# Will this change to a Trainium2 kernel pass its check?

The kernel runs 3 model parts in a row (gte, moonl, ernie) on the 8 cores of one Trainium2 chip. It is written with Tile and Bass and kept as a source tree under src/, which a build step joins into one file. The check builds it, runs it in the instruction-level simulator with the race detector on, and compares the outputs with a reference. The source before the change passes.

## The change

~~~diff
--- a/src/common/arena.py
+++ b/src/common/arena.py
@@ -4,7 +4,7 @@
 CONST, CONST_END = 16 * KB, 21 * KB
 LAND, LAND_END = 21 * KB, 58 * KB
 ACTS, ACTS_END = 58 * KB, 97 * KB
-W0, W1, W2, W3, END = 97 * KB, 142 * KB, 154 * KB, 186 * KB, 223 * KB + 512
+W0, W1, W2, W3, END = 97 * KB, 125 * KB, 137 * KB, 171 * KB, 223 * KB + 512
 BANK = 512
 def place(nc, plan):
     return SimpleNamespace(**{n: nc.alloc_sbuf_tensor_at(n, list(shape), dtype, offset=off) for n, (off, shape, dtype) in plan.items()})
--- a/src/common/exchange.py
+++ b/src/common/exchange.py
@@ -14,6 +14,12 @@
         peer = get_hbm_peer(arm.pa)
         k.nc.gpsimd.remote_dma(dst, src, remote_sem=arrived, local_sem=sent, pid=peer.peer_pid, routing_id=peer.peer_routing_id,
                                dma_engine_mask=peer.peer_dma_mask)
+def to_die(k, dst, src, x, arrived, sent):
+    for arm in k.nc.gpsimd.switch_core_id(n=ARMS):
+        peer = PhysicalAddress.from_phys(logical_to_physical_core_id(arm.logical ^ x))
+        mask = get_dma_mask_from_physical(arm.pa.phys, peer.phys)
+        assert mask == 0xFFFF, (arm.logical, x, mask)
+        k.nc.gpsimd.remote_dma(dst, src, remote_sem=arrived, local_sem=sent, pid=peer.pnc, routing_id=peer.rid, dma_engine_mask=mask)
 def route_to_first(arm):
     first = PhysicalAddress.from_phys(logical_to_physical_core_id(arm.logical - arm.logical % 8))
     return first, get_dma_mask_from_physical(arm.pa.phys, first.phys)
--- a/src/common/mlp.py
+++ b/src/common/mlp.py
@@ -1,39 +1,58 @@
 from src.common.isa import ALU
+SLOTS = 4
+def bank(k, cfg, b, g, j):
+    n = SLOTS * cfg.TOK
+    return k.bank.f32(b, n, rows=(0, cfg.TILES[cfg.GROUPS[g][0]][1]), at=j * n)
+def whole(k, cfg, b, g):
+    return k.bank.f32(b, len(cfg.GROUPS[g]) * SLOTS * cfg.TOK, rows=(0, cfg.TILES[cfg.GROUPS[g][0]][1]))
 def up_pe(k, cfg, xp, wg, wu, g, g0):
     pe, s = k.nc.tensor, k.s
-    tiles = cfg.GROUPS[g]
     if g >= 2:
         pe.wait_ge(s.hd, g0 + g - 1)
-    for w, bank, sem in ((wg, g % 2, s.gt), (wu, 2 + g % 2, s.up)):
-        ps = k.bank.f32(bank, len(tiles) * 2 * cfg.TOK).rearrange("p (j s n) -> p j s n", j=len(tiles), s=2)
-        for j, m in enumerate(tiles):
+    for w, b, sem in ((wg, g % 2, s.gt), (wu, 2 + g % 2, s.up)):
+        for j, f in enumerate(cfg.GROUPS[g]):
+            first, n = cfg.TILES[f]
+            out = bank(k, cfg, b, g, j).rearrange("p (s n) -> p s n", s=SLOTS)
             for t in range(cfg.KT):
-                last = pe.matmul(ps[:, j], w[:, t, m * 128 : (m + 1) * 128], xp[:, :, t, :], start=t == 0, stop=t == cfg.KT - 1)
+                last = pe.matmul(out, w[:, t, first : first + n], xp[:, :, t, :], start=t == 0, stop=t == cfg.KT - 1)
         last.then_inc(sem, 1)
 def up_act(k, cfg, buf, g, g0):
     act, s = k.nc.scalar, k.s
-    n = len(cfg.GROUPS[g]) * 2 * cfg.TOK
+    src = whole(k, cfg, g % 2, g)
     act.wait_ge(s.gt, g0 + g + 1)
     if g >= 2:
         act.wait_ge(s.hd, g0 + g - 1)
-    act.activation(buf[:, g % 2, :n], k.bank.f32(g % 2, n), cfg.FUNC).then_inc(s.ga, 1)
+    act.activation(buf[: src.shape[0], g % 2, : src.shape[1]], src, cfg.FUNC).then_inc(s.ga, 1)
 def up_dve(k, cfg, buf, hid, g, g0):
     dve, s = k.nc.vector, k.s
-    tiles = cfg.GROUPS[g]
-    n = len(tiles) * 2 * cfg.TOK
+    src, tiles = whole(k, cfg, 2 + g % 2, g), cfg.GROUPS[g]
     dve.wait_ge(s.up, g0 + g + 1)
     dve.wait_ge(s.ga, g0 + g + 1)
-    out = hid[:, tiles[0] : tiles[-1] + 1, :].rearrange("p m n -> p (m n)")
-    dve.tensor_tensor(out, buf[:, g % 2, :n], k.bank.f32(2 + g % 2, n), op=ALU.mult).then_inc(s.hd, 1)
-def down_pe(k, cfg, hid, wd, slot, bank, g0):
+    out = hid[: src.shape[0], tiles[0] : tiles[-1] + 1, :].rearrange("p m n -> p (m n)")
+    dve.tensor_tensor(out, buf[: src.shape[0], g % 2, : src.shape[1]], src, op=ALU.mult).then_inc(s.hd, 1)
+def down_pe(k, cfg, hid, wd, slot, g0):
     pe, s = k.nc.tensor, k.s
-    ps = k.bank.f32(bank, cfg.KT * cfg.TOK)
+    ps = k.bank.f32(4 + slot, cfg.KT * cfg.TOK)
     for g, tiles in enumerate(cfg.GROUPS):
-        if slot:
+        if slot == 1:
             pe.wait_ge(s.hd, g0 + g + 1)
         for f in tiles:
+            n = cfg.TILES[f][1]
             for m in range(cfg.KT):
-                last = pe.matmul(ps[:, m * cfg.TOK : (m + 1) * cfg.TOK], wd[:, f, m * 128 : (m + 1) * 128],
-                                 hid[:, f, slot * cfg.TOK : (slot + 1) * cfg.TOK], start=f == 0 and m == 0, stop=f == cfg.FT - 1 and m == cfg.KT - 1)
+                last = pe.matmul(ps[:, m * cfg.TOK : (m + 1) * cfg.TOK], wd[:n, f, m * 128 : (m + 1) * 128], hid[:n, f, slot * cfg.TOK : (slot + 1) * cfg.TOK],
+                                 start=f == 0 and m == 0, stop=f == len(cfg.TILES) - 1 and m == cfg.KT - 1)
     last.then_inc(s.dn, 1)
+def parts_act(k, cfg, part, d0, p0):
+    act, s = k.nc.scalar, k.s
+    for x in range(1, SLOTS):
+        act.wait_ge(s.dn, d0 + x)
+        act.copy(part[:, x - 1], k.bank.f32(4 + x, cfg.KT * cfg.TOK)).then_inc(s.pt, 1)
+def sum_dve(k, x, recv, u, arrived, u0):
+    dve, s = k.nc.vector, k.s
+    dve.wait_ge(arrived, 16 * (SLOTS - 1))
+    for j in range(SLOTS - 1):
+        if j:
+            dve.wait_ge(s.su, u0 + j)
+        dve.tensor_tensor(u, u if j else x, recv[:, j], op=ALU.add).then_inc(s.su, 1)
+    dve.wait_ge(s.su, u0 + SLOTS - 1)
 
--- a/src/common/shards.py
+++ b/src/common/shards.py
@@ -1,5 +1,6 @@
 PAIR = ("core_a", "core_b")
 HALF = "hbm"
+DIE = ("core_b", "hbm")
 CORE = ("core_a", "core_b", "hbm")
 def spec():
     out = {}
@@ -7,9 +8,9 @@
         out[f"gte_w_{n}"] = (None, PAIR)
         out[f"gte_b_{n}"] = (PAIR,)
     for layer in ("gte", "moonl"):
-        out[f"{layer}_w_gate"] = (None, HALF)
-        out[f"{layer}_w_up"] = (None, HALF)
-        out[f"{layer}_w_down"] = (HALF, None)
+        out[f"{layer}_w_gate"] = (None, DIE)
+        out[f"{layer}_w_up"] = (None, DIE)
+        out[f"{layer}_w_down"] = (DIE, None)
     for n in ("q", "k", "v"):
         out[f"ernie_w_{n}"] = (None, HALF)
     out["ernie_w_o"] = (HALF, None)
--- a/src/ernie/loads.py
+++ b/src/ernie/loads.py
@@ -9,14 +9,15 @@
     return cache(k, "kc", k.e.kc, "ernie_k_past")
 def values(k):
     return cache(k, "vc", k.e.vc, "ernie_v_past")
-def proj(k):
+def small(k):
     e = k.e
-    small = pieces("ewk", e.ewk[:], by_row(k, "ernie_w_k"), 8) + pieces("ewv", e.ewv[:], by_row(k, "ernie_w_v"), 8)
-    return small + pieces("ewq", e.ewq[:], by_row(k, "ernie_w_q"), 2)
+    return pieces("ewk", e.ewk[:], by_row(k, "ernie_w_k"), 8) + pieces("ewv", e.ewv[:], by_row(k, "ernie_w_v"), 8) + pieces("ewd", e.ewd[:], by_row(k, "ernie_w_down"), 3)
+def queries(k):
+    return pieces("ewq", k.e.ewq[:], by_row(k, "ernie_w_q"), 2)
 def out_w(k):
     return pieces("ewo", k.e.ewo[:], by_row(k, "ernie_w_o"), 2)
-def mlp_w(k):
-    e = k.e
-    up = pieces("ewg", e.ewg[:], by_row(k, "ernie_w_gate"), 4) + pieces("ewu", e.ewu[:], by_row(k, "ernie_w_up"), 4)
-    return up + pieces("ewd", e.ewd[:], by_row(k, "ernie_w_down"), 3)
+def gate_w(k):
+    return pieces("ewg", k.e.ewg[:], by_row(k, "ernie_w_gate"), 4)
+def up_w(k):
+    return pieces("ewu", k.e.ewu[:], by_row(k, "ernie_w_up"), 4)
 
--- a/src/ernie/plan.py
+++ b/src/ernie/plan.py
@@ -1,12 +1,13 @@
-from src.common.arena import ACTS_END, END, KB, W0, W1, W3, stack
+from src.common.arena import END, KB, W0, W1, W2, W3, stack
 from src.common.isa import BF, F32, P
 from src.moonl import plan as moonl
 LATER = moonl.KEEP["latA"][0]
 KEEP = {**stack(LATER, LATER + 2 * KB, ("h2R", (24, 1024), BF)), **stack(LATER + 2 * KB, LATER + 5 * KB, ("parts", (P, 8, 192), BF)), **stack(LATER + 5 * KB, LATER + 6 * KB, ("x2A", (P, 8, 24), F32))}
-CACHE = stack(W3, END, ("kc", (P, 6, 11, 128), BF), ("vc", (P, 6, 11, 128), BF))
-TURNED = stack(moonl.ACT_END, ACTS_END, ("kT", (P, 66, 128), BF))
-PROJ = {**stack(W1, W1 + 16 * KB, ("ewq", (P, 8, 1024), BF)), **stack(W1 + 38 * KB, W3, ("ewk", (P, 8, 128), BF), ("ewv", (P, 8, 128), BF))}
-MLP = stack(W0, W1, ("ewo", (P, 8, 1024), BF), ("ewg", (P, 8, 384), BF), ("ewu", (P, 8, 384), BF), ("ewd", (P, 3, 1024), BF))
+CACHE = stack(W3, W3 + 34 * KB, ("kc", (P, 6, 11, 128), BF), ("vc", (P, 6, 11, 128), BF))
+TURNED = stack(W0, W1, ("kT", (P, 66, 128), BF), ("ewg", (P, 8, 384), BF))
+PROJ = stack(W3 + 34 * KB, END, ("ewq", (P, 8, 1024), BF))
+SMALL = stack(W2 + 22 * KB + 512, W3, ("ewk", (P, 8, 128), BF), ("ewv", (P, 8, 128), BF), ("ewd", (P, 3, 1024), BF))
+MLP = stack(W2, W3, ("ewo", (P, 8, 1024), BF), ("ewu", (P, 8, 384), BF))
 PARTNER = stack(moonl.BASE, moonl.ACT["x2"][0], ("x6", (P, 2, 8, 3), BF), ("xoR", (P, 8, 3), F32))
 ACTS = stack(
     moonl.ACT["x2"][0], moonl.ACT["mact"][0],
@@ -16,5 +17,5 @@
     ("eact", (P, 72), F32), ("ehid", (P, 3, 24), BF), ("epart", (P, 192), BF), ("yT", (P, 8, 24), BF),
 )
 ROWS = {**stack(moonl.ACT["mhid"][0], moonl.ACT["mpart"][0], ("erows", (24, 1024), BF)), **stack(moonl.ACT["mact"][0] + 2 * KB, moonl.ACT["mhid"][0], ("hrow", (3, 1024), BF))}
-PLAN = {**KEEP, **CACHE, **TURNED, **PROJ, **MLP, **PARTNER, **ACTS, **ROWS}
+PLAN = {**KEEP, **CACHE, **TURNED, **PROJ, **SMALL, **MLP, **PARTNER, **ACTS, **ROWS}
 
--- a/src/gte/config.py
+++ b/src/gte/config.py
@@ -4,11 +4,12 @@
 KT = D // 128
 TOK = 80
 HALF_TOK = 40
-FT = 12
-GROUPS = [(0, 1, 2), (3, 4, 5), (6, 7, 8), (9, 10, 11)]
+FF = 768
+HIDDEN = [(128 * f, 128) for f in range(6)]
+GROUPS = [(f,) for f in range(6)]
 FUNC = ACT.Gelu_apprx_tanh
 EPS = 1e-5
 SCALE = 0.125
 TILES = ((0, 1, 2), (3, 4), (5, 6, 7))
-CFG = SimpleNamespace(KT=KT, TOK=TOK, FT=FT, GROUPS=GROUPS, FUNC=FUNC)
+CFG = SimpleNamespace(KT=KT, TOK=TOK, TILES=HIDDEN, GROUPS=GROUPS, FUNC=FUNC)
 
--- a/src/gte/loads.py
+++ b/src/gte/loads.py
@@ -17,9 +17,9 @@
     out += [load("gwo", g.woB[64 * x : 64 * x + 64], wo[128:192, x::2]) for x in range(2)]
     return out
 def gate_w(k):
-    return pieces("gwg", k.g.wg[:], by_row(k, "gte_w_gate"), 1)
+    return pieces("gwg", k.g.wg[:], by_row(k, "gte_w_gate"), 3)
 def up_w(k):
-    return pieces("gwu", k.g.wu[:], by_row(k, "gte_w_up"), 1)
+    return pieces("gwu", k.g.wu[:], by_row(k, "gte_w_up"), 3)
 def down_w(k):
     return pieces("gwd", k.g.wd[:], by_row(k, "gte_w_down"), 2)
 
--- a/src/gte/mlp.py
+++ b/src/gte/mlp.py
@@ -1,7 +1,6 @@
 from src.common import exchange, mlp, norms, warm
 from src.common.consts import col
 from src.common.exchange import GOT
-from src.common.isa import ALU
 from src.common.stream import landed
 from src.gte.config import CFG
 from src.gte.oproj import sums
@@ -12,39 +11,37 @@
     pe.wait_ge(s.no, 1)
     pe.wait_ge(s.nz, 2)
     pe.wait_ge(s.nr, 1)
-    pe.wait_ge(s.xx1, GOT)
+    pe.wait_ge(s.xx1, 3 * GOT)
     landed(k, pe, "gwg")
     landed(k, pe, "gwu")
-    for j in range(4):
+    for j in range(6):
         mlp.up_pe(k, CFG, g.x1T[:], g.wg, g.wu, j, 0)
     landed(k, pe, "gwd")
-    mlp.down_pe(k, CFG, g.hid, g.wd, 1, 4, 0)
-    mlp.down_pe(k, CFG, g.hid, g.wd, 0, 5, 0)
-    norms.ln_pe(k, 1, 0, g.zb[:], g.sq[:], sums(k, 6), 7)
-    warm.keep(k, 6, 7)
+    for slot in (1, 2, 3, 0):
+        mlp.down_pe(k, CFG, g.hid, g.wd, slot, 0)
+    norms.ln_pe(k, 1, 0, g.zb[:], g.sq[:], sums(k, 0), 1)
+    warm.keep(k, 6, 1)
 def act(k):
     act, g, s = k.nc.scalar, k.g, k.s
     act.preload_act_table(CFG.FUNC)
-    for j in range(4):
+    for j in range(6):
         mlp.up_act(k, CFG, g.act, j, 0)
     act.preload_act_table_set(norms.TABLES)
-    act.wait_ge(s.dn, 1)
-    act.copy(g.part[:], k.bank.f32(4, 480)).then_inc(s.pt, 1)
-    norms.ln_act(k, 1, 0, g.c[:], g.sq[:], g.rs[:], sums(k, 6), k.c.eps[:, 0:1])
+    mlp.parts_act(k, CFG, g.part, 0, 0)
+    norms.ln_act(k, 1, 0, g.c[:], g.sq[:], g.rs[:], sums(k, 0), k.c.eps[:, 0:1])
 def dve(k):
     dve, g, s = k.nc.vector, k.g, k.s
-    for j in range(4):
+    for j in range(6):
         mlp.up_dve(k, CFG, g.act, g.hid, j, 0)
     dve.wait_ge(s.no, 2)
-    dve.wait_ge(s.xp1, GOT)
-    dve.tensor_tensor(g.u[:], g.x1[:].rearrange("p t n -> p (t n)"), g.psum[:], op=ALU.add).then_inc(s.su, 1)
-    dve.wait_ge(s.su, 1)
-    dve.wait_ge(s.dn, 2)
-    norms.ln_dve_sum(k, 1, tiles(k.bank.f32(5, 480)), tiles(g.u[:]), g.zb[:], g.z[:])
-    norms.ln_dve(k, 1, 0, g.z[:], g.c[:], g.xg[:], g.rs[:], sums(k, 6), col(k, "gte_b_m"), (g.y0T[:],))
+    mlp.sum_dve(k, g.x1[:].rearrange("p t n -> p (t n)"), g.psum, g.u[:], s.xp1, 0)
+    dve.wait_ge(s.dn, 4)
+    norms.ln_dve_sum(k, 1, tiles(k.bank.f32(4, 480)), tiles(g.u[:]), g.zb[:], g.z[:])
+    norms.ln_dve(k, 1, 0, g.z[:], g.c[:], g.xg[:], g.rs[:], sums(k, 0), col(k, "gte_b_m"), (g.y0T[:],))
 def pool(k):
     g, s = k.g, k.s
-    k.nc.gpsimd.wait_ge(s.pt, 1)
-    exchange.to_partner(k, g.psum[:], g.part[:], s.xp1, s.s_part)
+    for x in range(1, 4):
+        k.nc.gpsimd.wait_ge(s.pt, x)
+        exchange.to_die(k, g.psum[:, x - 1], g.part[:, x - 1], x, s.xp1, s.s_part)
     norms.ln_pool(k, 1, 0, g.c[:], g.xg[:], col(k, "gte_g_m"))
 
--- a/src/gte/oproj.py
+++ b/src/gte/oproj.py
@@ -51,5 +51,6 @@
     g, s = k.g, k.s
     norms.ln_pool(k, 0, 0, g.c[:], g.xg[:], col(k, "gte_g_a"))
     k.nc.gpsimd.wait_ge(s.no, 1)
-    exchange.to_partner(k, g.x1T[:, 1], g.x1T[:, 0], s.xx1, s.s_x1)
+    for x in range(1, 4):
+        exchange.to_die(k, g.x1T[:, x], g.x1T[:, 0], x, s.xx1, s.s_x1)
 
--- a/src/gte/plan.py
+++ b/src/gte/plan.py
@@ -1,9 +1,8 @@
 from src.common.arena import ACTS, ACTS_END, KB, LAND, W0, W1, W2, W3, stack
 from src.common.isa import BF, F32, P
 KEEP = stack(LAND, LAND + 16 * KB, ("land0", (80, 8, 768), BF), ("recv", (40, 8, 192), BF))
-MLP = stack(W0, W1, ("wg", (P, 6, 1536), BF), ("wu", (P, 6, 1536), BF))
+MLP = stack(W0, W1, ("wg", (P, 6, 768), BF), ("wu", (P, 6, 768), BF), ("wd", (P, 6, 768), BF))
 WO = stack(W1, W2, ("woA", (P, 4, 768), BF), ("woB", (P, 2, 768), BF))
-WD = stack(W3 - 18 * KB, W3, ("wd", (P, 12, 768), BF))
 IN = stack(
     W2, W3,
     ("x", (P, 5, 768), BF), ("cs", (P, 2, 5, 32), BF), ("cs4", (P, 5, 2, 128), BF), ("wq", (P, 6, 192), BF), ("wk", (P, 6, 192), BF), ("wv", (P, 6, 192), BF),
@@ -18,8 +17,8 @@
 ACT = stack(
     ACTS + 1920, ACTS_END - 3 * KB,
     ("y0T", (P, 6, 80), BF), ("rows", (80, 768), BF), ("zb", (P, 6, 80), BF), ("z", (P, 6, 80), F32), ("c", (P, 6, 80), F32), ("xg", (P, 6, 80), F32), ("sq", (P, 6, 80), BF),
-    ("rs", (P, 80), F32), ("x1", (P, 6, 80), F32), ("x1T", (P, 2, 6, 80), BF), ("act", (P, 2, 480), F32), ("hid", (P, 12, 160), BF), ("part", (P, 480), BF),
-    ("psum", (P, 480), BF), ("u", (P, 480), F32), ("mT", (P, 6, 80), BF),
+    ("rs", (P, 80), F32), ("x1", (P, 6, 80), F32), ("x1T", (P, 4, 6, 80), BF), ("act", (P, 2, 320), F32), ("hid", (P, 6, 320), BF), ("part", (P, 3, 480), BF),
+    ("psum", (P, 3, 480), BF), ("u", (P, 480), F32), ("mT", (P, 6, 80), BF),
 )
-PLAN = {**KEEP, **MLP, **WO, **WD, **IN, **ATT, **OWN, **ACT}
+PLAN = {**KEEP, **MLP, **WO, **IN, **ATT, **OWN, **ACT}
 
--- a/src/moonl/config.py
+++ b/src/moonl/config.py
@@ -1,10 +1,12 @@
 from types import SimpleNamespace
 from src.common.isa import ACT
-KT, TOK, FT = 8, 64, 11
-GROUPS = [(0, 1, 2, 3), (4, 5, 6, 7), (8, 9, 10)]
+KT, TOK = 8, 64
+FF = 704
+HIDDEN = [(128 * f, 128) for f in range(5)] + [(640, 64)]
+GROUPS = [(0, 1), (2, 3), (4,), (5,)]
 FUNC = ACT.Silu
 EPS = 1e-6
 SCALE = 0.132680694
 BLOCKS = 4
-CFG = SimpleNamespace(KT=KT, TOK=TOK, FT=FT, GROUPS=GROUPS, FUNC=FUNC)
+CFG = SimpleNamespace(KT=KT, TOK=TOK, TILES=HIDDEN, GROUPS=GROUPS, FUNC=FUNC)
 
--- a/src/moonl/loads.py
+++ b/src/moonl/loads.py
@@ -13,11 +13,9 @@
 def out_w(k):
     wo = k.ins["moonl_w_o"][:, :].rearrange("(h r x) d -> h x r d", h=2, r=8)
     return [x for pair in zip(*(pieces("mwo", k.m.mwo[64 * h : 64 * h + 64], wo[h], 4) for h in range(2))) for x in pair]
-def gate_w(k):
-    return pieces("mwg", k.m.mwg[:], by_row(k, "moonl_w_gate"), 1)
-def up_w(k):
-    return pieces("mwu", k.m.mwu[:], by_row(k, "moonl_w_up"), 1)
+def gate_up_w(k):
+    return pieces("mwg", k.m.mwg[:], by_row(k, "moonl_w_gate"), 2) + pieces("mwu", k.m.mwu[:], by_row(k, "moonl_w_up"), 2)
 def down_w(k):
-    m, src = k.m, by_row(k, "moonl_w_down")
-    return pieces("mwd", m.mwd[:, 0:4], src[:, 0:4], 2) + pieces("mwd", m.mwd[:, 4:11], src[:, 4:11], 2)
+    m, src = k.m, k.ins["moonl_w_down"]
+    return pieces("mwd", m.mwd[:, 0:5], src[0:640, :].rearrange("(t p) n -> p t n", p=128), 2) + [load("mwd", m.mwd[0:64, 5], src[640:704, :])]
 
--- a/src/moonl/mlp.py
+++ b/src/moonl/mlp.py
@@ -6,46 +6,41 @@
 def pe(k, between):
     pe, m, s = k.nc.tensor, k.m, k.s
     pe.wait_ge(s.no, 5)
-    pe.wait_ge(s.xx2, GOT)
+    pe.wait_ge(s.xx2, 3 * GOT)
     landed(k, pe, "mwg")
     landed(k, pe, "mwu")
-    for g in range(3):
-        mlp.up_pe(k, CFG, m.h2[:], m.mwg, m.mwu, g, 4)
+    for g in range(4):
+        mlp.up_pe(k, CFG, m.h2[:], m.mwg, m.mwu, g, 6)
     between(0)
     landed(k, pe, "mwd")
-    mlp.down_pe(k, CFG, m.mhid, m.mwd, 1, 4, 4)
+    for slot in (1, 2, 3, 0):
+        mlp.down_pe(k, CFG, m.mhid, m.mwd, slot, 6)
     between(1)
-    mlp.down_pe(k, CFG, m.mhid, m.mwd, 0, 5, 4)
-    between(2)
 def act(k, between):
     act, m, s = k.nc.scalar, k.m, k.s
     act.preload_act_table(CFG.FUNC)
-    for g in range(3):
-        mlp.up_act(k, CFG, m.mact, g, 4)
+    for g in range(4):
+        mlp.up_act(k, CFG, m.mact, g, 6)
     between(0)
     act.preload_act_table_set(norms.TABLES)
-    act.wait_ge(s.dn, 3)
-    act.copy(m.mpart[:], k.bank.f32(4, 512)).then_inc(s.pt, 1)
+    mlp.parts_act(k, CFG, m.mpart, 4, 3)
     between(1)
-    between(2)
 def dve(k, between):
     dve, m, s = k.nc.vector, k.m, k.s
     x6 = k.e.x6
-    for g in range(3):
-        mlp.up_dve(k, CFG, m.mact, m.mhid, g, 4)
+    for g in range(4):
+        mlp.up_dve(k, CFG, m.mact, m.mhid, g, 6)
     between(0)
+    mlp.sum_dve(k, m.x2[:].rearrange("p t n -> p (t n)"), m.mrecv, m.mu[:], s.xp2, 3)
+    dve.wait_ge(s.dn, 8)
+    first = lambda ap: ap.rearrange("p (t n) -> p t n", t=8)[:, :, 0:3]
+    dve.tensor_tensor(x6[:, 0], first(k.bank.f32(4, 512)), first(m.mu[:]), op=ALU.add).then_inc(s.y3, 1)
     between(1)
-    dve.wait_ge(s.xp2, GOT)
-    dve.tensor_tensor(m.mu[:], m.x2[:].rearrange("p t n -> p (t n)"), m.mrecv[:], op=ALU.add).then_inc(s.su, 1)
-    dve.wait_ge(s.su, 2)
-    dve.wait_ge(s.dn, 4)
-    first = lambda ap: ap.rearrange("p (t n) -> p t n", t=8)[:, :, 0:3]
-    dve.tensor_tensor(x6[:, 0], first(k.bank.f32(5, 512)), first(m.mu[:]), op=ALU.add).then_inc(s.y3, 1)
-    between(2)
-    dve.tensor_tensor(m.y1T[:].rearrange("p t n -> p (t n)"), k.bank.f32(5, 512), m.mu[:], op=ALU.add).then_inc(s.y1, 1)
+    dve.tensor_tensor(m.y1T[:].rearrange("p t n -> p (t n)"), k.bank.f32(4, 512), m.mu[:], op=ALU.add).then_inc(s.y1, 1)
 def pool(k):
-    k.nc.gpsimd.wait_ge(k.s.pt, 2)
-    exchange.to_partner(k, k.m.mrecv[:], k.m.mpart[:], k.s.xp2, k.s.s_mpart)
+    for x in range(1, 4):
+        k.nc.gpsimd.wait_ge(k.s.pt, 3 + x)
+        exchange.to_die(k, k.m.mrecv[:, x - 1], k.m.mpart[:, x - 1], x, k.s.xp2, k.s.s_mpart)
     k.nc.gpsimd.wait_ge(k.s.y3, 1)
     exchange.to_partner(k, k.e.x6[:, 1], k.e.x6[:, 0], k.s.xy, k.s.s_y)
 
--- a/src/moonl/oproj.py
+++ b/src/moonl/oproj.py
@@ -42,5 +42,6 @@
     rms_dve(k, 2, 1, m.xg2[:], m.rs2[:], m.h2[:, 0])
 def pool(k):
     k.nc.gpsimd.wait_ge(k.s.no, 5)
-    exchange.to_partner(k, k.m.h2[:, 1], k.m.h2[:, 0], k.s.xx2, k.s.s_h2)
+    for x in range(1, 4):
+        exchange.to_die(k, k.m.h2[:, x], k.m.h2[:, 0], x, k.s.xx2, k.s.s_h2)
 
--- a/src/moonl/plan.py
+++ b/src/moonl/plan.py
@@ -1,9 +1,9 @@
-from src.common.arena import ACTS, ACTS_END, END, KB, LAND, LAND_END, W0, W1, W2, W3, stack
+from src.common.arena import ACTS, ACTS_END, END, KB, LAND, LAND_END, W1, W2, W3, stack
 from src.common.isa import BF, F32, P
 KEEP = stack(LAND + 16 * KB, LAND_END, ("land1", (64, 8, 1024), BF), ("latA", (P, 8, 2, 64), BF), ("krA", (96, 8, 64), BF), ("qA", (96, 8, 128), BF))
-MLP = stack(W0, W1, ("mwg", (P, 8, 1408), BF), ("mwu", (P, 8, 1408), BF))
-OUT = stack(W1, W3, ("mwo", (P, 8, 1024), BF), ("mwd", (P, 11, 1024), BF))
-IN = stack(W3, END, ("wq9", (P, 9, 12, 128), BF), ("wkv", (P, 8, 288), BF), ("lift", (P, 2, 2, 128), BF), ("tab", (64, 2, 16), BF), ("tab8", (64, 2, 8, 16), BF))
+MLP = {**stack(W1, W2, ("mwd", (P, 6, 1024), BF)), **stack(W2, W3, ("mwg", (P, 8, 704), BF), ("mwu", (P, 8, 704), BF))}
+OUT = stack(W3 + 34 * KB, END, ("mwo", (P, 8, 1024), BF))
+IN = stack(W3, W3 + 34 * KB, ("wq9", (P, 9, 12, 128), BF), ("wkv", (P, 8, 288), BF), ("lift", (P, 2, 2, 128), BF), ("tab", (64, 2, 16), BF), ("tab8", (64, 2, 8, 16), BF))
 BASE = ACTS + 1920 + 960 + 1536
 ATT = stack(
     BASE, ACTS_END,
@@ -14,11 +14,11 @@
 )
 ACT = stack(
     BASE, ACTS_END,
-    ("mixR", (64, 8, 128), BF), ("x2", (P, 8, 64), F32), ("xg2", (P, 8, 64), F32), ("rs2", (P, 64), F32), ("h2", (P, 2, 8, 64), BF),
-    ("mact", (P, 2, 512), F32), ("mhid", (P, 11, 128), BF), ("mpart", (P, 512), BF), ("mrecv", (P, 512), BF), ("y1T", (P, 8, 64), BF),
+    ("mixR", (64, 8, 128), BF), ("x2", (P, 8, 64), F32), ("xg2", (P, 8, 64), F32), ("rs2", (P, 64), F32), ("h2", (P, 4, 8, 64), BF),
+    ("mact", (P, 2, 512), F32), ("mhid", (P, 6, 256), BF), ("mpart", (P, 3, 512), BF), ("mrecv", (P, 3, 512), BF), ("y1T", (P, 8, 64), BF),
 )
 LATE = {**stack(ACT["xg2"][0], ACT["rs2"][0], ("mu", (P, 512), F32)), **stack(ACT["mact"][0], ACT["mhid"][0], ("mrows", (64, 1024), BF)),
-        **stack(ACT["mpart"][0], ACT["y1T"][0], ("sq2", (P, 8, 64), BF), ("mixT", (P, 8, 64), BF))}
+        **stack(ACT["mpart"][0], ACT["mrecv"][0], ("sq2", (P, 8, 64), BF)), **stack(ACT["mrecv"][0], ACT["y1T"][0], ("mixT", (P, 8, 64), BF))}
 ACT_END = ACT["y1T"][0] + 1024
 PLAN = {**KEEP, **MLP, **OUT, **IN, **ATT, **ACT, **LATE}
 
--- a/src/moonl/proj.py
+++ b/src/moonl/proj.py
@@ -64,7 +64,7 @@
     rotate(dve, s.rq, 0, (m.qr[:, 0], m.qr[:, 1]), halves[:, :, 0], halves[:, :, 1], cos, sin, [m.mt[:, j] for j in range(4)])
 def pool(k):
     pool, m, s = k.nc.gpsimd, k.m, k.s
-    for sem, sends in ((s.s_mix, 2), (s.s_x1, 1), (s.s_part, 1)):
+    for sem, sends in ((s.s_mix, 2), (s.s_x1, 3), (s.s_part, 3)):
         pool.wait_ge(sem, sends * SENT)
     pool.wait_ge(s.lx, 1)
     exchange.to_all(k, m.krA[64:96], m.krT[64:96, :], s.xk, s.s_lat, "repeat", "R p f -> S p R f")
--- a/src/schedule.py
+++ b/src/schedule.py
@@ -29,16 +29,15 @@
 from src.moonl import rows as m_rows
 def loads(k):
     s, gate = k.s, stream.gate
-    gwu, gwd, mwu, mwd, kc = g_loads.up_w(k), g_loads.down_w(k), m_loads.up_w(k), m_loads.down_w(k), e_loads.keys(k)
-    items = g_loads.own(k) + m_loads.queries(k) + gwu[:4]
-    items += [gate(s.s_mix, 2 * SENT)] + gwu[4:] + gwd[:4]
-    items += [gate(s.s_x1, SENT)] + gwd[4:] + m_loads.latent(k) + m_loads.out_w(k) + mwd[:2]
-    items += [gate(s.s_part, SENT), gate(s.up, 4)] + m_loads.gate_w(k) + mwu[:2]
-    items += [gate(s.s_lat, 4 * SENT)] + mwu[2:] + mwd[2:] + [gate(s.vp, 4)] + kc[:2]
-    items += [gate(s.s_mmix, SENT)] + kc[2:]
-    items += [gate(s.s_h2, SENT)] + e_loads.values(k) + e_loads.proj(k)
-    items += [gate(s.s_mpart, SENT)] + e_loads.out_w(k)
-    items += [gate(s.s_y, SENT)] + e_loads.mlp_w(k)
+    mwo, values = m_loads.out_w(k), e_loads.values(k)
+    items = g_loads.own(k) + g_loads.up_w(k) + g_loads.down_w(k) + m_loads.queries(k)
+    items += [gate(s.s_mix, 2 * SENT)] + m_loads.latent(k) + mwo[:2]
+    items += [gate(s.s_x1, 3 * SENT)] + mwo[2:] + m_loads.gate_up_w(k)
+    items += [gate(s.s_part, 3 * SENT)] + m_loads.down_w(k) + e_loads.small(k) + [gate(s.dn, 4)] + e_loads.gate_w(k)
+    items += [gate(s.s_lat, 4 * SENT), gate(s.vp, 4)] + e_loads.keys(k) + values[:2]
+    items += [gate(s.s_mmix, SENT)] + values[2:]
+    items += [gate(s.s_h2, 3 * SENT)] + e_loads.queries(k)
+    items += [gate(s.up, 10)] + e_loads.out_w(k) + e_loads.up_w(k)
     return items
 def sp(k):
     nc, s = k.nc, k.s
@@ -95,7 +94,7 @@
     m_lift.pe(k)
     m_attn.pe(k, k.ma)
     m_oproj.pe(k)
-    m_mlp.pe(k, lambda g: [e_keys.pe(k, n) for n in range(3 * g, 3 * g + 3)])
+    m_mlp.pe(k, lambda x: [e_keys.pe(k, n) for n in (range(4), range(4, 9))[x]])
     e_qkv.pe(k)
     e_attn.pe(k)
     m_rows.pe(k)
@@ -116,7 +115,7 @@
     m_lift.act(k)
     attention.act(k, k.ma)
     m_oproj.act(k)
-    m_mlp.act(k, lambda g: [e_keys.take(k, n) for n in range(3 * g, 3 * g + 3) if n % 2])
+    m_mlp.act(k, lambda x: [e_keys.take(k, n) for n in ((1, 3), (5, 7))[x]])
     e_qkv.act(k)
     e_attn.act(k)
     e_oproj.act(k)
@@ -136,7 +135,7 @@
     m_lift.dve(k)
     attention.dve(k, k.ma)
     m_oproj.dve(k)
-    m_mlp.dve(k, lambda g: [e_keys.take(k, n) for n in range(3 * g, 3 * g + 3) if n % 2 == 0])
+    m_mlp.dve(k, lambda x: [e_keys.take(k, n) for n in ((0, 2), (4, 6, 8))[x]])
     e_qkv.dve(k)
     e_attn.dve(k)
     m_rows.dve(k)
~~~

## Review

The change moves arenas, replaces the partner exchange of x1T, h2 and the parts by a four-core exchange and rewrites the load order. Which files does src/ hold, so that the places of waits and memory can be found?

~~~text
$ wc -l src/*
    1 src/NAME
  206 src/build.py
   27 src/common/arena.py
   70 src/common/attention.py
   50 src/common/consts.py
   29 src/common/exchange.py
    9 src/common/isa.py
   38 src/common/mlp.py
   61 src/common/norms.py
   19 src/common/params.py
    9 src/common/rope.py
   19 src/common/sems.py
   19 src/common/shards.py
   30 src/common/stream.py
    4 src/common/warm.py
   67 src/ernie/attn.py
    7 src/ernie/config.py
   22 src/ernie/keys.py
   21 src/ernie/loads.py
   71 src/ernie/mlp.py
   60 src/ernie/oproj.py
   19 src/ernie/plan.py
   44 src/ernie/qkv.py
   48 src/gte/attn.py
   13 src/gte/config.py
   24 src/gte/loads.py
   49 src/gte/mlp.py
   54 src/gte/oproj.py
   24 src/gte/plan.py
   90 src/gte/qkv.py
   16 src/gte/rows.py
   81 src/gte/turn.py
    6 src/main.py
   48 src/moonl/attn.py
    9 src/moonl/config.py
   34 src/moonl/inp.py
   47 src/moonl/lift.py
   22 src/moonl/loads.py
   50 src/moonl/mlp.py
   45 src/moonl/oproj.py
   23 src/moonl/plan.py
   76 src/moonl/proj.py
   11 src/moonl/reorder.py
   16 src/moonl/rows.py
  163 src/schedule.py
 1851 total
~~~

The listing gave 45 or so files, with src/schedule.py at 163 lines as the place of the orders. Which instructions does each engine run, in which order, and which queue issues the loads?

~~~text
$ cat -n src/schedule.py | sed -n '28,107p'
28	from src.moonl import reorder as m_reorder
29	from src.moonl import rows as m_rows
30	def loads(k):
31	    s, gate = k.s, stream.gate
32	    gwu, gwd, mwu, mwd, kc = g_loads.up_w(k), g_loads.down_w(k), m_loads.up_w(k), m_loads.down_w(k), e_loads.keys(k)
33	    items = g_loads.own(k) + m_loads.queries(k) + gwu[:4]
34	    items += [gate(s.s_mix, 2 * SENT)] + gwu[4:] + gwd[:4]
35	    items += [gate(s.s_x1, SENT)] + gwd[4:] + m_loads.latent(k) + m_loads.out_w(k) + mwd[:2]
36	    items += [gate(s.s_part, SENT), gate(s.up, 4)] + m_loads.gate_w(k) + mwu[:2]
37	    items += [gate(s.s_lat, 4 * SENT)] + mwu[2:] + mwd[2:] + [gate(s.vp, 4)] + kc[:2]
38	    items += [gate(s.s_mmix, SENT)] + kc[2:]
39	    items += [gate(s.s_h2, SENT)] + e_loads.values(k) + e_loads.proj(k)
40	    items += [gate(s.s_mpart, SENT)] + e_loads.out_w(k)
41	    items += [gate(s.s_y, SENT)] + e_loads.mlp_w(k)
42	    return items
43	def sp(k):
44	    nc, s = k.nc, k.s
45	    first = g_loads.inputs(k) + g_loads.out_w(k) + g_loads.gate_w(k)
46	    stream.issue(k, first, window=sems.RING)
47	    k.pid = nc.sync.partition_id()
48	    rest = loads(k)
49	    k.at = stream.places(first + rest)
50	    stream.issue(k, rest, len(first))
51	    for arrived, n, done in ((s.l0, 2, s.done0), (s.l1, 4, s.done1)):
52	        nc.sync.wait_ge(s.rw, n)
53	        nc.sync.wait_ge(arrived, FIRST_GOT)
54	        nc.sync.nop().then_inc(done, 1)
55	def pool(k):
56	    nc, s = k.nc, k.s
57	    consts.pool(k)
58	    g_qkv.pool_zeros(k)
59	    g_turn.pool(k)
60	    g_qkv.pool(k)
61	    exchange.hello(k)
62	    consts.pool_loads(k)
63	    attention.pool(k, k.ga)
64	    g_attn.pool(k)
65	    g_oproj.pool(k)
66	    m_reorder.pool(k)
67	    g_mlp.pool(k)
68	    m_inp.pool(k)
69	    m_proj.pool(k)
70	    m_lift.pool(k)
71	    g_rows.pool(k)
72	    attention.pool(k, k.ma)
73	    e_mlp.clear(k)
74	    m_attn.pool(k)
75	    m_oproj.pool(k)
76	    m_mlp.pool(k)
77	    m_rows.pool(k)
78	    e_oproj.pool(k)
79	    e_mlp.pool(k)
80	    nc.gpsimd.wait_ge(s.sent, 7 * SENT)
81	def pe(k):
82	    k.pid_pe = k.nc.tensor.partition_id()
83	    k.nc.tensor.wait_ge(k.s.ones, 1)
84	    warm.keep(k, 4, 7)
85	    g_turn.pe(k)
86	    g_qkv.pe(k)
87	    g_attn.pe(k, k.ga)
88	    g_turn.pe_own(k)
89	    params.pe(k)
90	    g_oproj.pe(k)
91	    g_mlp.pe(k)
92	    m_inp.pe(k)
93	    m_proj.pe(k)
94	    g_rows.pe(k)
95	    m_lift.pe(k)
96	    m_attn.pe(k, k.ma)
97	    m_oproj.pe(k)
98	    m_mlp.pe(k, lambda g: [e_keys.pe(k, n) for n in range(3 * g, 3 * g + 3)])
99	    e_qkv.pe(k)
100	    e_attn.pe(k)
101	    m_rows.pe(k)
102	    e_oproj.pe(k)
103	    e_mlp.pe(k)
104	    e_mlp.finish_pe(k)
105	def act(k):
106	    consts.act_loads(k)
107	    k.nc.scalar.preload_act_table_set("natural_log_exp_and_others")
~~~

The file listing gave src/schedule.py; its remaining lines hold the other engines. What order do the scalar and vector engines follow?

~~~text
$ cat -n src/schedule.py | sed -n '108,163p'
108	    g_turn.act(k)
109	    g_qkv.act(k)
110	    attention.act(k, k.ga)
111	    g_turn.act_own(k)
112	    g_oproj.act(k)
113	    g_mlp.act(k)
114	    m_inp.act(k)
115	    m_proj.act(k)
116	    m_lift.act(k)
117	    attention.act(k, k.ma)
118	    m_oproj.act(k)
119	    m_mlp.act(k, lambda g: [e_keys.take(k, n) for n in range(3 * g, 3 * g + 3) if n % 2])
120	    e_qkv.act(k)
121	    e_attn.act(k)
122	    e_oproj.act(k)
123	    e_mlp.act(k)
124	    e_mlp.finish_act(k)
125	def dve(k):
126	    k.pid_dve = k.nc.vector.partition_id()
127	    g_turn.dve(k)
128	    g_qkv.dve(k)
129	    attention.dve(k, k.ga)
130	    params.dve(k)
131	    g_oproj.dve(k)
132	    g_mlp.dve(k)
133	    m_inp.dve(k)
134	    m_proj.dve(k)
135	    g_rows.dve(k)
136	    m_lift.dve(k)
137	    attention.dve(k, k.ma)
138	    m_oproj.dve(k)
139	    m_mlp.dve(k, lambda g: [e_keys.take(k, n) for n in range(3 * g, 3 * g + 3) if n % 2 == 0])
140	    e_qkv.dve(k)
141	    e_attn.dve(k)
142	    m_rows.dve(k)
143	    e_oproj.dve(k)
144	    e_mlp.dve(k)
145	    e_mlp.finish_dve(k)
146	def run(tc, ins, outs):
147	    nc = tc.nc
148	    k = SimpleNamespace(tc=tc, nc=nc, ins=ins, outs=outs, s=sems.make(tc), bank=arena.Banks(nc), tables=consts.tables(nc))
149	    k.c, k.g, k.m, k.e = (arena.place(nc, p) for p in (consts.PLAN, g_plan.PLAN, m_plan.PLAN, e_plan.PLAN))
150	    s = k.s
151	    k.ga, k.ma = g_attn.describe(k), m_attn.describe(k)
152	    placed = [t[:] for part in (k.c, k.g, k.m, k.e) for t in vars(part).values()] + [k.bank.all[:]]
153	    rows = {s.done0: k.g.land0[:], s.done1: k.m.land1[:]}
154	    done = {(sem, 1): [t] for sem, t in rows.items()} | {(s.done2, 2): [t for t in placed if all(t.tensor.name != r.tensor.name for r in rows.values())]}
155	    with tc.tile_critical(name="layers", done=done):
156	        for program in (sp, pool, pe, act, dve):
157	            program(k)
158	    out = outs[0][:, :].rearrange("(j r) d -> j r d", r=8)
159	    with tc.If(k.pid == 0):
160	        nc.sync.dma_start(out[16:80], k.g.land0[0:64])
161	        nc.sync.dma_start(out[0:16], k.g.land0[64:80])
162	        nc.sync.dma_start(outs[1][:, :].rearrange("(i r) d -> i r d", r=8), k.m.land1[:])
163	    nc.scalar.dma_start(outs[2][:, :], k.e.erows[:])
~~~

The file listing gave src/common/arena.py at 27 lines. How do stack and place put tiles, and is overflow refused?

~~~text
$ cat -n src/common/arena.py | sed -n '1,27p'
1	from types import SimpleNamespace
2	from src.common.isa import BF, F32, P
3	KB = 1024
4	CONST, CONST_END = 16 * KB, 21 * KB
5	LAND, LAND_END = 21 * KB, 58 * KB
6	ACTS, ACTS_END = 58 * KB, 97 * KB
7	W0, W1, W2, W3, END = 97 * KB, 142 * KB, 154 * KB, 186 * KB, 223 * KB + 512
8	BANK = 512
9	def place(nc, plan):
10	    return SimpleNamespace(**{n: nc.alloc_sbuf_tensor_at(n, list(shape), dtype, offset=off) for n, (off, shape, dtype) in plan.items()})
11	def stack(start, end, *items):
12	    plan, at = {}, start
13	    for name, shape, dtype in items:
14	        size = 4 if dtype == F32 else 2
15	        for n in shape[1:]:
16	            size *= n
17	        plan[name] = (at, shape, dtype)
18	        at += (size + 31) // 32 * 32
19	    assert at <= end, (items[0][0], at, end)
20	    return plan
21	class Banks:
22	    def __init__(self, nc):
23	        self.all = nc.alloc_psum_tensor("banks", [P, 8 * BANK], F32)
24	    def f32(self, bank, cols, rows=(0, P), at=0):
25	        return self.all[rows[0]:rows[1], bank * BANK + at : bank * BANK + at + cols]
26	    def bf(self, bank, cols, rows=(0, P), at=0):
27	        return self.all[rows[0]:rows[1], bank * BANK + at // 2 : bank * BANK + (at + cols) // 2].bitcast(BF)
~~~

Hazards are banks 4 to 7 of the four down slots, and early loads over gte inputs and caches. The listing gave src/common/norms.py at 61 lines. Which semaphores do ln_pe, ln_act, ln_dve and ln_pool use, and in what order against the copies of parts?

~~~text
$ cat -n src/common/norms.py | sed -n '1,61p'
1	from src.common import warm
2	from src.common.isa import ACT, ALU, cast, spread
3	TABLES = "natural_log_exp_and_others"
4	def colsum(nc, out, ones, src, tiles):
5	    for j, t in enumerate(tiles):
6	        last = nc.tensor.matmul(out, ones, src[:, t, :], start=j == 0, stop=j == len(tiles) - 1)
7	    return last
8	def act_rstd(k, total, count, eps, n, rs):
9	    act, s = k.nc.scalar, k.s
10	    act.activation(rs, total, ACT.Ln, bias=eps, scale=1.0 / count).then_inc(s.nl, 1)
11	    act.wait_ge(s.nl, n + 1)
12	    act.activation(rs, rs, ACT.Exp, scale=-0.5).then_inc(s.nr, 1)
13	def ln_pe(k, ln, rms, zb, sq, psum, idle):
14	    nc, s = k.nc, k.s
15	    tiles = list(range(zb.shape[1]))
16	    warm.keep(k, 3, idle)
17	    nc.tensor.wait_ge(s.nz, 2 * ln + 1)
18	    colsum(nc, psum[0], k.c.ones[:], zb, tiles).then_inc(s.ns, 1)
19	    warm.keep(k, 4, idle)
20	    nc.tensor.wait_ge(s.nq, ln + rms + 1)
21	    colsum(nc, psum[1], k.c.ones[:], sq, tiles).then_inc(s.ns, 1)
22	def ln_act(k, ln, rms, c, sq, rs, psum, eps):
23	    act, s = k.nc.scalar, k.s
24	    act.wait_ge(s.nc, ln + 1)
25	    act.activation(sq, c, ACT.Square).then_inc(s.nq, 1)
26	    act.wait_ge(s.ns, 2 * ln + rms + 2)
27	    act_rstd(k, psum[1], 128 * c.shape[1], eps, ln + rms, rs)
28	def ln_pool(k, ln, rms, c, xg, gain):
29	    pool, s = k.nc.gpsimd, k.s
30	    pool.wait_ge(s.nc, ln + 1)
31	    pool.tensor_tensor(xg, c, cast(gain, c.shape[2]), op=ALU.mult).then_inc(s.ng, 1)
32	def ln_dve_sum(k, ln, a, b, zb, z):
33	    dve, s = k.nc.vector, k.s
34	    dve.tensor_tensor(zb, a, b, op=ALU.add).then_inc(s.nz, 1)
35	    dve.tensor_tensor(z, a, b, op=ALU.add).then_inc(s.nz, 1)
36	def ln_dve(k, ln, rms, z, c, xg, rs, psum, bias, outs):
37	    dve, s = k.nc.vector, k.s
38	    n, toks = z.shape[1:]
39	    dve.wait_ge(s.ns, 2 * ln + rms + 1)
40	    dve.wait_ge(s.nz, 2 * ln + 2)
41	    dve.scalar_tensor_tensor(c, spread(psum[0], 1, n), -1.0 / (128 * n), z, op0=ALU.mult, op1=ALU.add).then_inc(s.nc, 1)
42	    dve.wait_ge(s.ng, ln + rms + 1)
43	    dve.wait_ge(s.nr, ln + rms + 1)
44	    dve.tensor_tensor(c, xg, spread(rs, 1, n), op=ALU.mult).then_inc(s.nt, 1)
45	    dve.wait_ge(s.nt, ln + 1)
46	    for out in outs:
47	        dve.tensor_tensor(out, c, cast(bias, toks), op=ALU.add).then_inc(s.no, 1)
48	def rms_act(k, ln, rms, x, sq, rs, psum, tiles, eps):
49	    act, s = k.nc.scalar, k.s
50	    act.activation(sq, x, ACT.Square).then_inc(s.nq, 1)
51	    act.wait_ge(s.ns, 2 * ln + rms + 1)
52	    act_rstd(k, psum, 128 * tiles, eps, ln + rms, rs)
53	def rms_pe(k, ln, rms, sq, psum, tiles):
54	    nc, s = k.nc, k.s
55	    nc.tensor.wait_ge(s.nq, ln + rms + 1)
56	    colsum(nc, psum, k.c.ones[:], sq, tiles).then_inc(s.ns, 1)
57	def rms_dve(k, ln, rms, xg, rs, out):
58	    dve, s = k.nc.vector, k.s
59	    dve.wait_ge(s.ng, ln + rms + 1)
60	    dve.wait_ge(s.nr, ln + rms + 1)
61	    dve.tensor_tensor(out, xg, spread(rs, 1, xg.shape[1]), op=ALU.mult).then_inc(s.no, 1)
~~~

The listing gave src/ernie/keys.py at 22 lines. Which banks and waits do the key transposes use, which the change now puts after four up groups and after the down slots?

~~~text
$ cat -n src/ernie/keys.py | sed -n '1,22p'
1	from src.common.exchange import SENT
2	from src.common.stream import landed
3	GROUPS = [list(range(g, min(g + 8, 66))) for g in range(0, 66, 8)]
4	def bank(k, g):
5	    return k.bank.bf(6 + g % 2, 128 * len(GROUPS[g]))
6	def pe(k, g):
7	    pe, e, s = k.nc.tensor, k.e, k.s
8	    if g == 0:
9	        landed(k, pe, "kc")
10	    if g >= 2:
11	        pe.wait_ge(s.kev_a if g % 2 else s.kev_d, g // 2)
12	    for x, n in enumerate(GROUPS[g]):
13	        last = pe.transpose(bank(k, g)[:, 128 * x : 128 * x + 128], e.kc[:, n // 11, n % 11, :], k.c.id[:])
14	    last.then_inc(s.kp, 1)
15	def take(k, g):
16	    s = k.s
17	    engine, copy, sem = (k.nc.scalar, k.nc.scalar.copy, s.kev_a) if g % 2 else (k.nc.vector, k.nc.vector.tensor_copy, s.kev_d)
18	    if g < 2:
19	        engine.wait_ge(s.s_mmix, SENT)
20	    engine.wait_ge(s.kp, g + 1)
21	    first = GROUPS[g][0]
22	    copy(k.e.kT[:, first : first + len(GROUPS[g])].rearrange("p t n -> p (t n)"), bank(k, g)).then_inc(sem, 1)
~~~

Decisive lines: src/ernie/keys.py line 5 uses banks 6 and 7, and the new down slots 2 and 3 write the same banks after the key groups 0 to 3. No copy of group 2 or 3 is waited for in down_pe. Which increments and waits exist for kev_a, kev_d, kp, pt and vp?

~~~text
$ grep -rnE 'kev_a|kev_d|s\.kp|s\.pt|s\.vp|s\.hd|s\.dn|s\.su' src
src/gte/mlp.py:31:    act.wait_ge(s.dn, 1)
src/gte/mlp.py:32:    act.copy(g.part[:], k.bank.f32(4, 480)).then_inc(s.pt, 1)
src/gte/mlp.py:40:    dve.tensor_tensor(g.u[:], g.x1[:].rearrange("p t n -> p (t n)"), g.psum[:], op=ALU.add).then_inc(s.su, 1)
src/gte/mlp.py:41:    dve.wait_ge(s.su, 1)
src/gte/mlp.py:42:    dve.wait_ge(s.dn, 2)
src/gte/mlp.py:47:    k.nc.gpsimd.wait_ge(s.pt, 1)
src/gte/qkv.py:41:        last.then_inc(s.vp, 1)
src/gte/qkv.py:52:        act.wait_ge(s.vp, i + 1)
src/ernie/attn.py:11:    pe.wait_ge(s.kev_d, 5)
src/ernie/attn.py:12:    pe.wait_ge(s.kev_a, 4)
src/ernie/keys.py:11:        pe.wait_ge(s.kev_a if g % 2 else s.kev_d, g // 2)
src/ernie/keys.py:14:    last.then_inc(s.kp, 1)
src/ernie/keys.py:17:    engine, copy, sem = (k.nc.scalar, k.nc.scalar.copy, s.kev_a) if g % 2 else (k.nc.vector, k.nc.vector.tensor_copy, s.kev_d)
src/ernie/keys.py:20:    engine.wait_ge(s.kp, g + 1)
src/moonl/mlp.py:27:    act.wait_ge(s.dn, 3)
src/moonl/mlp.py:28:    act.copy(m.mpart[:], k.bank.f32(4, 512)).then_inc(s.pt, 1)
src/moonl/mlp.py:39:    dve.tensor_tensor(m.mu[:], m.x2[:].rearrange("p t n -> p (t n)"), m.mrecv[:], op=ALU.add).then_inc(s.su, 1)
src/moonl/mlp.py:40:    dve.wait_ge(s.su, 2)
src/moonl/mlp.py:41:    dve.wait_ge(s.dn, 4)
src/moonl/mlp.py:47:    k.nc.gpsimd.wait_ge(k.s.pt, 2)
src/moonl/lift.py:22:    last.then_inc(s.vp, 1)
src/moonl/lift.py:39:    dve.wait_ge(s.vp, 4)
src/schedule.py:37:    items += [gate(s.s_lat, 4 * SENT)] + mwu[2:] + mwd[2:] + [gate(s.vp, 4)] + kc[:2]
src/common/mlp.py:6:        pe.wait_ge(s.hd, g0 + g - 1)
src/common/mlp.py:18:        act.wait_ge(s.hd, g0 + g - 1)
src/common/mlp.py:27:    dve.tensor_tensor(out, buf[:, g % 2, :n], k.bank.f32(2 + g % 2, n), op=ALU.mult).then_inc(s.hd, 1)
src/common/mlp.py:33:            pe.wait_ge(s.hd, g0 + g + 1)
src/common/mlp.py:38:    last.then_inc(s.dn, 1)
src/common/sems.py:10:    "kp", "kev_a", "kev_d", "eq", "er", "erp", "es", "em", "emp", "ew", "ev", "en", "eo", "er2", "er3", "ex", "eg", "eh", "ed", "ef", "ey",
~~~

The listing gave src/common/mlp.py at 38 lines. Which waits did the old down_pe hold, and is each hd increment made before the vector engine copies key groups?

~~~text
$ cat -n src/common/mlp.py | sed -n '1,38p'
1	from src.common.isa import ALU
2	def up_pe(k, cfg, xp, wg, wu, g, g0):
3	    pe, s = k.nc.tensor, k.s
4	    tiles = cfg.GROUPS[g]
5	    if g >= 2:
6	        pe.wait_ge(s.hd, g0 + g - 1)
7	    for w, bank, sem in ((wg, g % 2, s.gt), (wu, 2 + g % 2, s.up)):
8	        ps = k.bank.f32(bank, len(tiles) * 2 * cfg.TOK).rearrange("p (j s n) -> p j s n", j=len(tiles), s=2)
9	        for j, m in enumerate(tiles):
10	            for t in range(cfg.KT):
11	                last = pe.matmul(ps[:, j], w[:, t, m * 128 : (m + 1) * 128], xp[:, :, t, :], start=t == 0, stop=t == cfg.KT - 1)
12	        last.then_inc(sem, 1)
13	def up_act(k, cfg, buf, g, g0):
14	    act, s = k.nc.scalar, k.s
15	    n = len(cfg.GROUPS[g]) * 2 * cfg.TOK
16	    act.wait_ge(s.gt, g0 + g + 1)
17	    if g >= 2:
18	        act.wait_ge(s.hd, g0 + g - 1)
19	    act.activation(buf[:, g % 2, :n], k.bank.f32(g % 2, n), cfg.FUNC).then_inc(s.ga, 1)
20	def up_dve(k, cfg, buf, hid, g, g0):
21	    dve, s = k.nc.vector, k.s
22	    tiles = cfg.GROUPS[g]
23	    n = len(tiles) * 2 * cfg.TOK
24	    dve.wait_ge(s.up, g0 + g + 1)
25	    dve.wait_ge(s.ga, g0 + g + 1)
26	    out = hid[:, tiles[0] : tiles[-1] + 1, :].rearrange("p m n -> p (m n)")
27	    dve.tensor_tensor(out, buf[:, g % 2, :n], k.bank.f32(2 + g % 2, n), op=ALU.mult).then_inc(s.hd, 1)
28	def down_pe(k, cfg, hid, wd, slot, bank, g0):
29	    pe, s = k.nc.tensor, k.s
30	    ps = k.bank.f32(bank, cfg.KT * cfg.TOK)
31	    for g, tiles in enumerate(cfg.GROUPS):
32	        if slot:
33	            pe.wait_ge(s.hd, g0 + g + 1)
34	        for f in tiles:
35	            for m in range(cfg.KT):
36	                last = pe.matmul(ps[:, m * cfg.TOK : (m + 1) * cfg.TOK], wd[:, f, m * 128 : (m + 1) * 128],
37	                                 hid[:, f, slot * cfg.TOK : (slot + 1) * cfg.TOK], start=f == 0 and m == 0, stop=f == cfg.FT - 1 and m == cfg.KT - 1)
38	    last.then_inc(s.dn, 1)
~~~

The lines in src/ named no race rule. Where do the libraries implement the race check of PSUM and SBUF accesses, and are unordered accesses of two engines reported?

~~~text
$ grep -rnE '[Rr]ace (detect|condition)|race_detect|detect_race' lib/concourse
(library or docs, not printed)
~~~

The grep pointed to lib/concourse/race_detector.pyi. Does the detector judge by happens-before order through semaphores, or by times in the run?

~~~text
$ cat -n lib/concourse/race_detector.pyi | sed -n '1,80p'
(library or docs, not printed)
~~~

The listing gave src/moonl/inp.py at 34 lines. Which banks does it write straight after the gte feed-forward, whose parts now stay in banks 5 to 7, and behind which waits?

~~~text
$ cat -n src/moonl/inp.py | sed -n '1,34p'
1	from src.common import warm
2	from src.common.consts import col
3	from src.common.isa import ALU, cast, spread
4	from src.common.norms import rms_act, rms_dve, rms_pe
5	from src.common.stream import landed
6	TILES = [0, 1, 2, 3, 4, 5, 0, 1]
7	def x(k, first, last):
8	    return k.g.y0T[:, TILES[first] : TILES[last] + 1, 0:64]
9	def act(k):
10	    m = k.m
11	    k.nc.scalar.wait_ge(k.s.no, 3)
12	    rms_act(k, 2, 0, x(k, 0, 5), m.msq[:], m.mrs[:], k.bank.f32(0, 64), 8, k.c.eps[:, 1:2])
13	def pe(k):
14	    pe, m, s = k.nc.tensor, k.m, k.s
15	    pe.wait_ge(s.mt8, 1)
16	    pt = k.bank.bf(5, 128)
17	    for j in range(2):
18	        last = pe.transpose(pt[:, 64 * j : 64 * j + 64], m.tab8[:, j].rearrange("p r d -> p (r d)"), k.c.id[:64, :64])
19	    last.then_inc(s.mtp, 1)
20	    rms_pe(k, 2, 0, m.msq[:], k.bank.f32(0, 64), TILES)
21	    warm.keep(k, 5, 7)
22	def dve(k):
23	    dve, m, s = k.nc.vector, k.m, k.s
24	    gain = col(k, "moonl_g_a")
25	    dve.wait_ge(s.no, 3)
26	    dve.tensor_tensor(m.mxg[:, 0:6], x(k, 0, 5), cast(gain[:, 0:6], 64), op=ALU.mult)
27	    dve.tensor_tensor(m.mxg[:, 6:8], x(k, 6, 7), cast(gain[:, 6:8], 64), op=ALU.mult).then_inc(s.ng, 1)
28	    dve.wait_ge(s.mtp, 1)
29	    dve.tensor_copy(m.csT[:].rearrange("p j n -> p (j n)"), k.bank.bf(5, 128)).then_inc(s.mtc, 1)
30	    rms_dve(k, 2, 0, m.mxg[:], m.mrs[:], m.h[:])
31	def pool(k):
32	    pool, m, s = k.nc.gpsimd, k.m, k.s
33	    landed(k, pool, "mtab")
34	    pool.tensor_copy(m.tab8[:], spread(m.tab[:], 2, 8)).then_inc(s.mt8, 1)
~~~

The listing gave src/ernie/loads.py at 21 lines. How is the vc load cut, so that the two pieces issued before s_mmix can be placed against tiles that live in wkv and lift?

~~~text
$ cat -n src/ernie/loads.py | sed -n '1,21p'
1	from concourse import bass
2	from src.common.stream import by_row, load, pieces
3	def cache(k, name, dst, source):
4	    half = k.pid % 2
5	    src = k.ins[source][:, :, :, :].rearrange("(i c x) h (p t) d -> c x h i p t d", c=4, x=2, p=128)[bass.ds(k.pid // 2, 1)].squeeze(0)
6	    return [load(name, dst[:, 3 * j + i], src[bass.ds(core, 1), bass.ds(half, 1), i].squeeze(0).squeeze(0))
7	            for j, core in enumerate((half, 1 - half)) for i in range(3)]
8	def keys(k):
9	    return cache(k, "kc", k.e.kc, "ernie_k_past")
10	def values(k):
11	    return cache(k, "vc", k.e.vc, "ernie_v_past")
12	def proj(k):
13	    e = k.e
14	    small = pieces("ewk", e.ewk[:], by_row(k, "ernie_w_k"), 8) + pieces("ewv", e.ewv[:], by_row(k, "ernie_w_v"), 8)
15	    return small + pieces("ewq", e.ewq[:], by_row(k, "ernie_w_q"), 2)
16	def out_w(k):
17	    return pieces("ewo", k.e.ewo[:], by_row(k, "ernie_w_o"), 2)
18	def mlp_w(k):
19	    e = k.e
20	    up = pieces("ewg", e.ewg[:], by_row(k, "ernie_w_gate"), 4) + pieces("ewu", e.ewu[:], by_row(k, "ernie_w_up"), 4)
21	    return up + pieces("ewd", e.ewd[:], by_row(k, "ernie_w_down"), 3)
~~~

The lines showed that src/moonl/inp.py writes bank 5 behind the gte norm, and that the detector judges by ordering and also reports bank conflicts. They do not show the mask value or the placement of every early load. The first two vc pieces end at 187.5 KB plus 5632 bytes, below wkv at 198 KB. Does the run report banks 6 and 7?

## Verdict

1. The change gives the moonl feed-forward four down slots, in banks 4 to 7 (4 + slot), instead of two in banks 4 and 5. Key groups 0 to 3 now run in between(0) and groups 4 to 8 after the slots.
2. src/ernie/keys.py line 5 puts key groups in banks 6 and 7. Formerly down_pe never touched those banks, and keys.py line 11 ordered each key group's reuse of them through kev_a or kev_d.
3. Now PE waits kev_d 1 and kev_a 1 before groups 2 and 3, so the copies of groups 2 (vector, bank 6) and 3 (scalar, bank 7) are not waited for. down_pe waits hd up to 10, raised by up_dve before take(2). Slots 2 and 3 then write banks 6 and 7 while the copies may still read: the race of most weight.
4. Likewise group 4 waits kev_d 2, which does not cover the scalar copy of slot 2 from bank 6 in parts_act.
5. Gte is closed there: ln_pe waits nq, which the scalar engine raises after parts_act, and slot 1 waits hd 6 before banks 0 and 1 are reused.
6. Memory: kT and ewg over wg, wu, wd are behind dn 4 or s_mmix; ewo and ewu over mwg, mwu behind up 10. Sums fit the arenas.
7. Open: the 0xFFFF mask and readers of gte inputs under mwg.

Forecast: data race.

## The check

~~~text
tile_stack_gte_moonl_ernie.py: 43 modules, 1710 lines
E   concourse.bass_interp.WorkerRaceCondition: Worker process crashed during simulation: 1 (exit code 1), 2 (exit code 1), 3 (exit code 1), 4 (exit code 1), 5 (exit code 1), 6 (exit code 1), 7 (exit code 1), 8 (exit code 1)
E   Worker 1 raised bass_rust.PsumBankConflict: PSUM bank conflict (core 0): PE WRITE(banks) and the earlier DVE READ(banks) both use PSUM bank 6, partitions 0-31, and nothing orders them: the earlier instruction is DVE instruction #131 and engine PE is only synchronized with DVE instructions through #130. Two engines may not access one 2048-byte PSUM bank within the same 32-partition quadrant at the same time, reads included and whether or not their bytes overlap (here partitions 0-127 on DVE and 0-127 on PE): the bank is one single-ported RAM per partition and the hardware does not arbitrate. On trn2 the NEFF runs to completion and NRT reports TRAINIUM_NC_ERROR_TYPE_PSUM_COLLISION (NRT_EXEC_COMPLETED_WITH_ERR, code 1004), a colliding read can return corrupted data and a colliding Activation or DVE write is mostly dropped; measured for every pairing of a PE write, an Activation read or write and a DVE read or write in one block, clean across quadrants and across banks. Order the two with a semaphore wait, or put them on different banks. (neuron-cc's scheduler fences such pairs, in a
E   Prior Instruction I-8326 : DVE TensorCopy wait:S[kp]>=3 out=[dt.bfloat16@timed_kernel/kT_215_set+2048:[[8448, 128], [1, 1024]]] in=[dt.bfloat16@banks_set+6144:[[8192, 128], [1, 1024]]]  update:S[kev_d]++1 layer=timed_kernel
E   Current Instruction I-7208 :  PE Matmult out=[dt.float32@banks_set+3072:[[4096, 128], [1, 64]]] in=[dt.bfloat16@timed_kernel/mhid_202_set+128:[[1536, 128], [1, 64]], dt.bfloat16@timed_kernel/mwd_163_set:[[6144, 128], [1, 128]]] start_tensor_calc=True stop_tensor_calc=False tile_size=(128, 128) tile_position=(0, 0)  layer=timed_kernel
E   Prior READ AP: PhysicalAccessPattern(ap=[[8192, 128], [1, 1024]], offset=6144, dtype=dt.bfloat16, dynamic_ap_info=None, memref='banks', memsetref='banks_set', shape_register=None, bass_ap=None)
E   Current WRITE AP: PhysicalAccessPattern(ap=[[4096, 128], [1, 64]], offset=3072, dtype=dt.float32, dynamic_ap_info=None, memref='banks', memsetref='banks_set', shape_register=None, bass_ap=None)
E   Prior Instruction Traceback:
E     File "test_sim_stack_gte_moonl_ernie.py", line 1161, in test_tile_stack_gte_moonl_ernie
E       _rtest()
E     File "test_sim_stack_gte_moonl_ernie.py", line 867, in test_tile_stack_gte_moonl_ernie
E       _ret = tile_stack_gte_moonl_ernie_kernel(tc, ins, outs)
E     File "src/main.py:6, in tile_stack_gte_moonl_ernie_kernel
E       schedule__run(tc, ins, outs)
E     File "src/schedule.py:156, in schedule__run
E       program(k)
E     File "src/schedule.py:138, in schedule__dve
E       moonl_mlp__dve(k, lambda x: [ernie_keys__take(k, n) for n in ((0, 2), (4, 6, 8))[x]])
E     File "src/moonl/mlp.py:33, in moonl_mlp__dve
E       between(0)
E     File "src/schedule.py:138, in <lambda>
E       moonl_mlp__dve(k, lambda x: [ernie_keys__take(k, n) for n in ((0, 2), (4, 6, 8))[x]])
E     File "src/ernie/keys.py:22, in ernie_keys__take
E       copy(k.e.kT[:, first : first + len(ernie_keys__GROUPS[g])].rearrange("p t n -> p (t n)"), ernie_keys__bank(k, g)).then_inc(sem, 1)
E   Current Instruction Traceback:
E     File "test_sim_stack_gte_moonl_ernie.py", line 1161, in test_tile_stack_gte_moonl_ernie
E       _rtest()
E     File "test_sim_stack_gte_moonl_ernie.py", line 867, in test_tile_stack_gte_moonl_ernie
E       _ret = tile_stack_gte_moonl_ernie_kernel(tc, ins, outs)
E     File "src/main.py:6, in tile_stack_gte_moonl_ernie_kernel
E       schedule__run(tc, ins, outs)
E     File "src/schedule.py:156, in schedule__run
E       program(k)
E     File "src/schedule.py:97, in schedule__pe
E       moonl_mlp__pe(k, lambda x: [ernie_keys__pe(k, n) for n in (range(4), range(4, 9))[x]])
E     File "src/moonl/mlp.py:17, in moonl_mlp__pe
E       common_mlp__down_pe(k, moonl_config__CFG, m.mhid, m.mwd, slot, 6)
E     File "src/common/mlp.py:42, in common_mlp__down_pe
E       last = pe.matmul(ps[:, m * cfg.TOK : (m + 1) * cfg.TOK], wd[:n, f, m * 128 : (m + 1) * 128], hid[:n, f, slot * cfg.TOK : (slot + 1) * cfg.TOK],
E   (The other workers' errors are in this exception's `raised`, and on stderr.)
1 failed
~~~

## Finding the cause

The run confirmed it: PE wrote bank 6 in a down slot while the vector copy of key group 2 was unordered. Slot 0 now ends in bank 4, which the vector engine reads again for y1T. Does the ernie projection write bank 4 or 5 before that read is ordered?

~~~text
$ cat -n src/ernie/qkv.py | sed -n '1,44p'
1	from src.common.consts import col
2	from src.common.exchange import GOT
3	from src.common.isa import ACT, ALU, cast, spread
4	from src.common.norms import act_rstd
5	from src.common.stream import landed
6	def act(k):
7	    act, e, s = k.nc.scalar, k.e, k.s
8	    act.wait_ge(s.y3, 1)
9	    act.wait_ge(s.xy, GOT)
10	    act.activation(e.esq[:], e.x6[:], ACT.Square).then_inc(s.nq, 1)
11	    act.wait_ge(s.ns, 7)
12	    act_rstd(k, k.bank.f32(0, 6), 1024, k.c.eps[:, 1:2], 4, e.ers[:])
13	def pe(k):
14	    pe, e, s = k.nc.tensor, k.e, k.s
15	    pe.wait_ge(s.nq, 5)
16	    for t in range(8):
17	        last = pe.matmul(k.bank.f32(0, 6).rearrange("p (s n) -> p s n", s=2), k.c.ones[:], e.esq[:, :, t, :], start=t == 0, stop=t == 7)
18	    last.then_inc(s.ns, 1)
19	    for name in ("ewk", "ewv", "ewq"):
20	        landed(k, pe, name)
21	    pe.wait_ge(s.no, 6)
22	    ps = k.bank.f32(1, 60).rearrange("p (j s n) -> p j s n", j=10, s=2)
23	    for j in range(10):
24	        w, first = ((e.ewq, 128 * j), (e.ewk, 0), (e.ewv, 0))[max(0, j - 7)]
25	        for t in range(8):
26	            last = pe.matmul(ps[:, j], w[:, t, first : first + 128], e.eh6[:, :, t, :], start=t == 0, stop=t == 7)
27	    last.then_inc(s.eq, 1)
28	    pe.wait_ge(s.er, 1)
29	    pe.matmul(k.bank.f32(2, 54), k.c.swap_f[:], e.qk[:, 0:9].rearrange("p j n -> p (j n)"), start=True, stop=True).then_inc(s.erp, 1)
30	def dve(k):
31	    dve, e, s = k.nc.vector, k.e, k.s
32	    dve.wait_ge(s.y3, 1)
33	    dve.wait_ge(s.xy, GOT)
34	    dve.tensor_tensor(e.exg[:], e.x6[:], spread(cast(col(k, "ernie_g_a"), 3), 1, 2), op=ALU.mult).then_inc(s.ng, 1)
35	    dve.wait_ge(s.ng, 5)
36	    dve.wait_ge(s.nr, 5)
37	    dve.tensor_tensor(e.eh6[:], e.exg[:], spread(e.ers[:].rearrange("p (s n) -> p s n", s=2), 2, 8), op=ALU.mult).then_inc(s.no, 1)
38	    dve.wait_ge(s.eq, 1)
39	    dve.tensor_copy(e.qk[:].rearrange("p j n -> p (j n)"), k.bank.f32(1, 60)).then_inc(s.er, 1)
40	    dve.wait_ge(s.er, 1)
41	    dve.tensor_scalar(e.et[:], e.qk[:, 0:9], k.c.ecs[:, 0:1], None, op0=ALU.mult).then_inc(s.er, 1)
42	    dve.wait_ge(s.er, 2)
43	    dve.wait_ge(s.erp, 1)
44	    dve.scalar_tensor_tensor(e.eq6[:].rearrange("p j n -> p (j n)"), k.bank.f32(2, 54), k.c.ecs[:, 1:2], e.et[:].rearrange("p j n -> p (j n)"), op0=ALU.mult, op1=ALU.add).then_inc(s.er, 1)
~~~

The listing gave src/ernie/attn.py at 67 lines, and the grep showed its waits on kev_d 5 and kev_a 4. Which banks does it write, and is the last vector read of bank 4 ordered before them?

~~~text
$ cat -n src/ernie/attn.py | sed -n '1,67p'
1	from src.common.isa import ACT, ALU, AX, spread
2	from src.common.stream import landed
3	from src.ernie.config import COLS, NK, SCALE, SEQ, SPLIT
4	PARTS = ((3, 0, SPLIT), (4, SPLIT, NK - SPLIT))
5	def bank(k, part):
6	    b, _, n = PARTS[part]
7	    return k.bank.f32(b, COLS * n).rearrange("p (t c) -> p t c", c=COLS)
8	def pe(k):
9	    pe, e, s = k.nc.tensor, k.e, k.s
10	    pe.wait_ge(s.er, 3)
11	    pe.wait_ge(s.kev_d, 5)
12	    pe.wait_ge(s.kev_a, 4)
13	    new = k.bank.f32(5, COLS)
14	    for j in range(SEQ):
15	        q = e.eq6[:, 0:8, j]
16	        pe.matmul(new[:, 8 * j : 8 * j + 8], e.eq6[:, 8, j : j + 1].to_broadcast([128, 128]), q, start=j == 0, stop=j == SEQ - 1)
17	    for part, (_, first, n) in enumerate(PARTS):
18	        for t in range(n):
19	            for j in range(SEQ):
20	                last = pe.matmul(bank(k, part)[:, t, 8 * j : 8 * j + 8], e.kT[:, 11 * j + first + t, :], e.eq6[:, 0:8, j], start=t == 0 and j == 0, stop=t == n - 1 and j == SEQ - 1)
21	        last.then_inc(s.es, 1)
22	    pe.wait_ge(s.em, 4)
23	    pe.transpose(k.bank.f32(6, 128, rows=(0, COLS)), e.m1[:], k.c.id_f[:]).then_inc(s.emp, 1)
24	    pe.wait_ge(s.em, 6)
25	    for part, (_, _, n) in enumerate(PARTS):
26	        pe.matmul(bank(k, part), k.c.ones[:COLS, :], spread(e.dg[:], 1, n), start=False, stop=True, skip_group_check=True).then_inc(s.emp, 1)
27	    pe.matmul(new, k.c.ones[:COLS, :], e.dg[:], start=False, stop=True, skip_group_check=True).then_inc(s.emp, 1)
28	    landed(k, pe, "vc")
29	    pe.wait_ge(s.ew, 2)
30	    for t in range(NK):
31	        last = pe.matmul(k.bank.f32(0, COLS), k.c.ones[:], e.pT[:, t, :], start=t == 0, stop=t == NK - 1)
32	    last.then_inc(s.ev, 1)
33	    for j in range(SEQ):
34	        for t in range(NK):
35	            last = pe.matmul(k.bank.f32(1, COLS)[:, 8 * j : 8 * j + 8], e.vc[:, j, t, :], e.pT[:, t, 8 * j : 8 * j + 8], start=t == 0, stop=t == NK - 1)
36	    last.then_inc(s.ev, 1)
37	def act(k):
38	    act, e, s = k.nc.scalar, k.e, k.s
39	    for part, (_, first, n) in enumerate(PARTS):
40	        act.wait_ge(s.emp, 2 + part)
41	        act.activation(e.pT[:, first : first + n, :], bank(k, part), ACT.Exp, scale=SCALE).then_inc(s.ew, 1)
42	    act.wait_ge(s.emp, 4)
43	    act.activation(e.pn[:], k.bank.f32(5, COLS), ACT.Exp, scale=SCALE).then_inc(s.ew, 1)
44	def dve(k):
45	    dve, e, s = k.nc.vector, k.e, k.s
46	    for part, dst in enumerate((e.m1, e.m2)):
47	        dve.wait_ge(s.es, part + 1)
48	        dve.tensor_reduce(dst[:], bank(k, part).rearrange("p t c -> p c t"), axis=AX.X, op=ALU.max).then_inc(s.em, 1)
49	    dve.wait_ge(s.em, 1)
50	    dve.tensor_tensor(e.m1[:], e.m1[:], k.bank.f32(5, COLS), op=ALU.max).then_inc(s.em, 1)
51	    dve.wait_ge(s.em, 3)
52	    dve.tensor_tensor(e.m1[:], e.m1[:], e.m2[:], op=ALU.max).then_inc(s.em, 1)
53	    dve.wait_ge(s.emp, 1)
54	    dve.tensor_reduce(e.m3[:], k.bank.f32(6, 128, rows=(0, COLS)), axis=AX.X, op=ALU.max).then_inc(s.em, 1)
55	    dve.wait_ge(s.em, 5)
56	    dve.tensor_scalar(e.dg[:], k.c.id[:COLS, :COLS], e.m3[:], -1.0, op0=ALU.mult, op1=ALU.mult).then_inc(s.em, 1)
57	    groups = lambda ap: ap.rearrange("p (j g) -> p j g", g=8)
58	    dve.wait_ge(s.ew, 3)
59	    dve.tensor_tensor(groups(e.pvn[:]), groups(e.pn[:]), spread(e.qk[:, 9, :], 2, 8), op=ALU.mult).then_inc(s.en, 1)
60	    dve.wait_ge(s.ev, 1)
61	    dve.tensor_tensor(e.tot[:], k.bank.f32(0, COLS), e.pn[:], op=ALU.add).then_inc(s.en, 1)
62	    dve.wait_ge(s.en, 2)
63	    dve.reciprocal(e.tot[:], e.tot[:]).then_inc(s.en, 1)
64	    dve.wait_ge(s.ev, 2)
65	    dve.tensor_tensor(e.pvn[:], k.bank.f32(1, COLS), e.pvn[:], op=ALU.add).then_inc(s.en, 1)
66	    dve.wait_ge(s.en, 4)
67	    dve.tensor_tensor(e.emix[:], e.pvn[:], e.tot[:], op=ALU.mult).then_inc(s.en, 1)
~~~

The message names src/moonl/mlp.py line 17 as the call of down_pe. Which exact lines does the changed file hold, so that waits can be placed there?

~~~text
$ cat -n src/moonl/mlp.py | sed -n '1,46p'
1	from src.common import exchange, mlp, norms
2	from src.common.exchange import GOT
3	from src.common.isa import ALU
4	from src.common.stream import landed
5	from src.moonl.config import CFG
6	def pe(k, between):
7	    pe, m, s = k.nc.tensor, k.m, k.s
8	    pe.wait_ge(s.no, 5)
9	    pe.wait_ge(s.xx2, 3 * GOT)
10	    landed(k, pe, "mwg")
11	    landed(k, pe, "mwu")
12	    for g in range(4):
13	        mlp.up_pe(k, CFG, m.h2[:], m.mwg, m.mwu, g, 6)
14	    between(0)
15	    landed(k, pe, "mwd")
16	    for slot in (1, 2, 3, 0):
17	        mlp.down_pe(k, CFG, m.mhid, m.mwd, slot, 6)
18	    between(1)
19	def act(k, between):
20	    act, m, s = k.nc.scalar, k.m, k.s
21	    act.preload_act_table(CFG.FUNC)
22	    for g in range(4):
23	        mlp.up_act(k, CFG, m.mact, g, 6)
24	    between(0)
25	    act.preload_act_table_set(norms.TABLES)
26	    mlp.parts_act(k, CFG, m.mpart, 4, 3)
27	    between(1)
28	def dve(k, between):
29	    dve, m, s = k.nc.vector, k.m, k.s
30	    x6 = k.e.x6
31	    for g in range(4):
32	        mlp.up_dve(k, CFG, m.mact, m.mhid, g, 6)
33	    between(0)
34	    mlp.sum_dve(k, m.x2[:].rearrange("p t n -> p (t n)"), m.mrecv, m.mu[:], s.xp2, 3)
35	    dve.wait_ge(s.dn, 8)
36	    first = lambda ap: ap.rearrange("p (t n) -> p t n", t=8)[:, :, 0:3]
37	    dve.tensor_tensor(x6[:, 0], first(k.bank.f32(4, 512)), first(m.mu[:]), op=ALU.add).then_inc(s.y3, 1)
38	    between(1)
39	    dve.tensor_tensor(m.y1T[:].rearrange("p t n -> p (t n)"), k.bank.f32(4, 512), m.mu[:], op=ALU.add).then_inc(s.y1, 1)
40	def pool(k):
41	    for x in range(1, 4):
42	        k.nc.gpsimd.wait_ge(k.s.pt, 3 + x)
43	        exchange.to_die(k, k.m.mrecv[:, x - 1], k.m.mpart[:, x - 1], x, k.s.xp2, k.s.s_mpart)
44	    k.nc.gpsimd.wait_ge(k.s.y3, 1)
45	    exchange.to_partner(k, k.e.x6[:, 1], k.e.x6[:, 0], k.s.xy, k.s.s_y)
~~~

The lines showed that er, waited for at the head of ernie attention, is raised after y1T on the vector engine, so bank 4 is ordered. Only banks 6 and 7 lack waits among the lines read. Do waits on kev_d, kev_a and pt around the down slots cure the reported conflict?

The message names a PE matmul of down_pe (slot 2, bank 6) against the vector copy of key group 2, which waits kp 3 and raises kev_d to 2. In src/moonl/mlp.py between(0) transposes groups 0 to 3 into banks 6 and 7; keys.py line 11 waits for the copies of groups 0 and 1, none for those of 2 and 3. The loop over slots (1, 2, 3, 0) then writes bank 4 + slot. The hd increments precede the copies in the vector order, so waits on hd do not cover them. The new bank choice in down_pe set it off. The same loop leaves parts_act, which copies slots 2 and 3 out of banks 6 and 7 and raises pt to 5 and 6, unordered with groups 4 and 5 of between(1).

~~~diff
--- a/src/moonl/mlp.py
+++ b/src/moonl/mlp.py
@@ -14,7 +14,10 @@
     between(0)
     landed(k, pe, "mwd")
     for slot in (1, 2, 3, 0):
+        if slot >= 2:
+            pe.wait_ge((s.kev_d, s.kev_a)[slot - 2], 2)
         mlp.down_pe(k, CFG, m.mhid, m.mwd, slot, 6)
+    pe.wait_ge(s.pt, 6)
     between(1)
 def act(k, between):
     act, m, s = k.nc.scalar, k.m, k.s
~~~

The conflict on bank 6 should go, and the later one between parts_act and key groups 4 and 5 should not appear. No new cycle is expected, because the awaited copies depend on nothing later on PE. The check likely passes; the mask assertion has already held in this build.

~~~text
tile_stack_gte_moonl_ernie.py: 43 modules, 1713 lines
E   concourse.bass_interp.WorkerRaceCondition: Worker process crashed during simulation: 2 (exit code 1), 3 (exit code 1), 4 (exit code 1), 5 (exit code 1), 6 (exit code 1), 7 (exit code 1), 8 (exit code 1)
E   Worker 2 raised bass_rust.SemaphoreRace: Pool (I-8760) clears semaphore 216:s_mpart from 48 to 0 but is not ordered after these increments of it, which may then land after it:
E     Pool (I-3413) (incremented it to 16)
E     Pool (I-3672) (incremented it to 32)
E     Pool (I-3931) (incremented it to 48)
E   (The other workers' errors are in this exception's `raised`, and on stderr.)
1 failed
~~~

The bank conflict no longer appears; the run now reports a semaphore race on s_mpart, cleared at the end by Pool without order after its three increments. Do end waits on s_mpart and on s_y, whose gate the change likewise took away, cure it?

The message names semaphore s_mpart, cleared from 48 to 0 by Pool, unordered after three increments of 16 (to_die sends of mpart, src/moonl/mlp.py). The sends name s_mpart as their sent semaphore, and the change adds no wait on it. Before the change, gate(s.s_mpart, SENT) and gate(s.s_y, SENT) in loads of src/schedule.py made sp wait for the sends. The change removed both gates and moved the loads behind them to other places in the list. The remaining end wait of Pool is on s.sent. s_y has one send of 16, with the same gap.

~~~diff
--- a/src/schedule.py
+++ b/src/schedule.py
@@ -76,6 +76,8 @@
     m_rows.pool(k)
     e_oproj.pool(k)
     e_mlp.pool(k)
+    nc.gpsimd.wait_ge(s.s_mpart, 3 * SENT)
+    nc.gpsimd.wait_ge(s.s_y, SENT)
     nc.gpsimd.wait_ge(s.sent, 7 * SENT)
 def pe(k):
     k.pid_pe = k.nc.tensor.partition_id()
~~~

The semaphore race on s_mpart should go, and none on s_y should follow. The waits stand at the end of the Pool program, after all its sends were issued, so they block nothing else. The check likely passes with matching outputs.

~~~text
tile_stack_gte_moonl_ernie.py: 43 modules, 1715 lines
Relative error of output 0 in the simulator: 3.685e-03
Relative error of output 1 in the simulator: 6.470e-03
Relative error of output 2 in the simulator: 8.131e-03
1 passed
~~~

The fix was run again with one part left out at a time (lines of the changed kernel):
- src/moonl/mlp.py:17: needed; without it: E   concourse.bass_interp.WorkerRaceCondition: Worker process crashed during simulation: 1 (exit code 1), 2 (exit code 1), 3 (exit code 1), 4 (exit code 1), 5 (exit code 1), 6 (exit code 1), 7 (exit c
- src/moonl/mlp.py:18: needed; without it: E   concourse.bass_interp.WorkerRaceCondition: Worker process crashed during simulation: 1 (exit code 1), 2 (exit code 1), 3 (exit code 1), 4 (exit code 1), 5 (exit code 1), 6 (exit code 1), 7 (exit c
- src/schedule.py:79: needed; without it: E   concourse.bass_interp.WorkerRaceCondition: Worker process crashed during simulation: 2 (exit code 1), 3 (exit code 1), 4 (exit code 1), 5 (exit code 1), 6 (exit code 1), 7 (exit code 1), 8 (exit c

## Why

In src/moonl/mlp.py the changed down slots 2 and 3 write PSUM banks 6 and 7, where src/ernie/keys.py puts the key groups. The first run reported a PsumBankConflict on bank 6: PE's matmul of slot 2 was not ordered after the vector copy of group 2. With waits on kev_d, kev_a and pt it no longer appeared; both places were listed as needed, but those messages are cut off before the race's name.

The verdict held, but the first try overlooked that the change had also removed sp's gate on s_mpart: a SemaphoreRace followed. Pool's waits on s_mpart and s_y ended it; the runs do not separate the two.

In these runs moonl's down slots in the key groups' banks failed without waits for the copies and held with them; the original kept its down slots in banks 4 and 5.

Read before the verdict: src/schedule.py:28-107, src/schedule.py:108-163, src/common/arena.py:1-27, src/common/norms.py:1-61, src/ernie/keys.py:1-22, src/common/mlp.py:1-38, lib/concourse/race_detector.pyi:1-80, src/moonl/inp.py:1-34, src/ernie/loads.py:1-21.
